# Will this change to a Trainium2 kernel pass its check?

The kernel runs 3 model parts in a row (internvit, dcn, santa) on the 8 cores of one Trainium2 chip. It is written with Tile and Bass and kept as a source tree under src/, which a build step joins into one file. The check builds it, runs it in the instruction-level simulator with the race detector on, and compares the outputs with a reference. The source before the change passes.

## The change

~~~diff
--- a/src/dcn/plan.py
+++ b/src/dcn/plan.py
@@ -3,12 +3,12 @@
 def buffers():
     return [
         Buf("dcn_bc0p1", [128, 2], F32, "load", "dcn_first"),
-        Buf("dcn_xT", [128, 8, 8, 64], BF16, "iv_up0", "dcn_first"),
+        Buf("dcn_xT", [128, 8, 8, 64], BF16, "iv_proj1", "dcn_first"),
         Buf("dcn_own", [128, 2, 8, 64], BF16, "dcn_first", "dcn_first"),
         Buf("dcn_hid1", [128, 2, 8, 64], BF16, "dcn_first", "dcn_deep3"),
-        Buf("dcn_hid1r", [128, 8, 2, 64], BF16, "iv_up0", "dcn_deep2"),
+        Buf("dcn_hid1r", [128, 8, 2, 64], BF16, "iv_proj1", "dcn_deep2"),
         Buf("dcn_x1", [128, 2, 8, 64], BF16, "dcn_first", "dcn_deep3"),
-        Buf("dcn_x1r", [128, 8, 2, 64], BF16, "iv_up0", "dcn_cross1"),
+        Buf("dcn_x1r", [128, 8, 2, 64], BF16, "iv_proj1", "dcn_cross1"),
         Buf("dcn_hid2", [128, 8, 64], BF16, "dcn_deep2", "dcn_deep3"),
         Buf("dcn_x2", [128, 16, 64], BF16, "dcn_cross1", "dcn_join"),
         Buf("dcn_c", [128, 16, 64], BF16, "dcn_cross1", "sa_norm"),
--- a/src/internvit/front.py
+++ b/src/internvit/front.py
@@ -24,32 +24,33 @@
     pairs = norm_in.turn_rows(env, turns)
     qkv.values(env, 0, mms)
     norm_in.spread(env, 1, pairs)
-    units.early_maxima()
     qkv.keys_queries(env, 1, mms)
-    qkv.values(env, 1, mms)
-    return units, mms
-def vectors(env, ring):
-    for page in (0, 1):
-        env.vectors.turn(page, ring)
-    proj.scaled_biases(env)
-    fold.bias(env, ring)
-    fold.gain(env)
-    for half in (0, 1):
-        proj.residual(env, half, ring)
+    units.early_maxima(0)
+    qkv.values(env, 1, mms, lambda: units.early_maxima(1))
+    return units
 def attention(env, units):
     sb = env.sb
     env.stream.enter("iv_attend0", 8)
     units.late_maxima()
-    first = Project(env, 0, units.row)
-    steps = {11: first.project, 12: first.center, 13: first.send}
+    first = Project(env, 0, units.plain)
+    steps = {
+        9: [
+            lambda: env.exchange.scatter(sb["iv_mixr0"][:], sb["iv_mixT"][:, 0]),
+            lambda: env.vectors.turn(0, units.plain),
+            lambda: env.vectors.turn(1, units.plain),
+        ],
+        10: [lambda: proj.scaled_biases(env), lambda: proj.residual(env, 0, units.plain)],
+        11: [lambda: fold.bias(env, units.plain), lambda: fold.gain(env), first.project],
+        12: [first.center],
+        13: [first.send],
+        14: [lambda: proj.residual(env, 1, units.plain)],
+    }
     for k in range(16):
         if k % 4 == 0 and k:
             env.stream.enter(f"iv_attend{k // 4}")
         units.slot(k)
-        if k == 8:
-            env.exchange.scatter(sb["iv_mixr0"][:], sb["iv_mixT"][:, 0])
-        if k in steps:
-            steps[k]()
+        for step in steps.get(k, []):
+            step()
     units.finish()
     env.exchange.scatter(sb["iv_mixr1"][:], sb["iv_mixT"][:, 1])
 
--- a/src/internvit/plan.py
+++ b/src/internvit/plan.py
@@ -45,10 +45,10 @@
     out += halves("iv_tmp", [128, 8, 64], F32, proj, finish)
     out += halves("iv_inv_m", [128, 2, 64], F32, proj, normed)
     out += halves("iv_h2", [128, 8, 64], BF16, proj, down)
-    out += halves("iv_h2all", [128, 8, 8, 64], BF16, ("load", "iv_up0"), up)
+    out += halves("iv_h2all", [128, 8, 8, 64], BF16, ("load", "iv_proj1"), up)
     out += halves("iv_hid", [128, 4, 512], BF16, up, down)
     out += halves("iv_part", [128, 8, 8, 64], BF16, down, ("iv_down1", "dcn_cross1"))
-    out += halves("iv_recv", [128, 8, 512], BF16, ("iv_up0", "iv_up0"), finish)
+    out += halves("iv_recv", [128, 8, 512], BF16, ("iv_proj1", "iv_proj1"), finish)
     out += halves("iv_yT", [128, 8, 64], BF16, finish, ("sa_norm", "sa_norm"))
     out += halves("iv_rows", [64, 1024], BF16, ("sa_norm", "sa_norm"), ("sa_finish", "sa_finish"))
     return out
--- a/src/internvit/qkv.py
+++ b/src/internvit/qkv.py
@@ -21,12 +21,14 @@
         for h in (0, 1):
             rows = slice(64 * h, 64 * h + 64)
             evac.biased(nc, "dve" if h else "act", sb[f"iv_{name}{h}"][0:64, tokens], ps[rows, :], bias[rows, :])
-def values(env, half, ring):
+def values(env, half, ring, between=None):
     nc, sb = env.nc, env.sb
     ps = ring.next([128, 4, 128])
     for i in range(4):
         t = 4 * half + i
         accumulate(nc, ps[:, i, :], [(sb["iv_hT"][:, c, t * 128 : (t + 1) * 128], sb["iv_wv"][:, c, :]) for c in range(CHUNKS)])
+        if between and i == 1:
+            between()
     out = sb["iv_v"][:, 4 * half : 4 * half + 4, :].rearrange("p t (g e) -> p t g e", e=64)
     for h in (0, 1):
         bias = repeat(sb["iv_bv"][:, 64 * h : 64 * h + 64], 1, 4)
--- a/src/internvit/scores.py
+++ b/src/internvit/scores.py
@@ -2,27 +2,28 @@
 from src.common.tokens import CUTS, pick
 from src.internvit.config import SCALE
 UNITS = [(0, 0), (0, 1), (1, 0), (1, 1)]
-AHEAD = 6
+AHEAD = 7
 class Attention:
     def __init__(self, env):
         self.env, self.nc, self.sb = env, env.nc, env.sb
-        self.plain, self.shifted = env.banks.ring(0, 1), env.banks.ring(2, 4)
-        self.mixed, self.row = env.banks.ring(6), env.banks.ring(7)
-        self.scores, self.acc = {}, {}
+        self.plain, self.shifted, self.mixed = env.banks.ring(0, 1), env.banks.ring(2, 4), env.banks.ring(6, 7)
+        self.scores, self.acc, self.rows = {}, {}, {}
     def row_maxima(self, u, i, b):
         half, h = UNITS[u]
         q, k, t = self.sb[f"iv_q{h}"], self.sb[f"iv_k{h}"], 4 * half + i
         ps = self.plain.next([128, 512])
         self.nc.tensor.matmul(ps[:], q[:, t * 128 : (t + 1) * 128], k[:, b * 512 : (b + 1) * 512], start=True, stop=True)
         softmax.row_max(self.nc, self.sb[f"iv_tops{u}"][:, i, b : b + 1], ps[:])
+    def least(self, u):
+        softmax.minus_max(self.nc, self.sb[f"iv_max{UNITS[u][1]}"][:, :, 64:65], self.sb[f"iv_tops{u}"][:])
+    def turn_maxima(self, u):
+        ps = self.rows[u] = self.plain.next([65, 4, 128])
+        for i in range(4):
+            self.nc.tensor.matmul(ps[:, i, :], self.sb[f"iv_max{UNITS[u][1]}"][:, i, :], self.env.consts.identity[:], start=True, stop=True)
     def shift(self, u):
         half, h = UNITS[u]
-        nc, top = self.nc, self.sb[f"iv_max{h}"]
-        softmax.minus_max(nc, top[:, :, 64:65], self.sb[f"iv_tops{u}"][:])
-        ps = self.row.next([65, 4, 128])
-        for i in range(4):
-            nc.tensor.matmul(ps[:, i, :], top[:, i, :], self.env.consts.identity[:], start=True, stop=True)
-        nc.scalar.copy(self.sb[f"iv_q{h}"][64:65, half * 512 : (half + 1) * 512], ps[64:65].rearrange("p i n -> p (i n)"))
+        ps = self.rows.pop(u)
+        self.nc.scalar.copy(self.sb[f"iv_q{h}"][64:65, half * 512 : (half + 1) * 512], ps[64:65].rearrange("p i n -> p (i n)"))
     def shifted_scores(self, slot):
         u, pair = divmod(slot, 4)
         half, h = UNITS[u]
@@ -51,19 +52,27 @@
         for first, n, row in CUTS[half]:
             out = self.sb["iv_mixT"][mine, half, :, first : first + n]
             self.nc.vector.tensor_mul(out, pick(acc[mine, :], half, first, n, row), pick(inv[mine, 0, :], half, first, n, row))
-    def early_maxima(self):
-        for u in (0, 1):
-            for i in range(4):
-                self.row_maxima(u, i, 0)
+    def early_maxima(self, u):
+        for i in range(4):
+            self.row_maxima(u, i, 0)
     def late_maxima(self):
         for i in range(4):
             self.row_maxima(0, i, 1)
+        self.least(0)
+        self.row_maxima(1, 0, 1)
+        self.turn_maxima(0)
         self.shift(0)
-        for i in range(2):
+        for i in (1, 2):
             self.row_maxima(1, i, 1)
         self.shifted_scores(0)
     def slot(self, k):
         self.weights(k)
+        if k % 4 == 2 and k < 14:
+            self.shift(k // 4 + 1)
+        if k % 4 == 1 and k > 4:
+            self.divide(k // 4 - 1)
+        if k % 4 == 1 and k < 13:
+            self.least(k // 4 + 1)
         if k < 15:
             self.shifted_scores(k + 1)
         u, i = divmod(k + AHEAD, 4)
@@ -72,10 +81,8 @@
                 self.row_maxima(u, i, b)
         if k:
             self.gather_values(k - 1)
-        if i == 0 and 1 <= u - 1 < 4:
-            self.shift(u - 1)
-        if k and k % 4 == 0:
-            self.divide(k // 4 - 1)
+        if k % 4 == 1 and k < 13:
+            self.turn_maxima(k // 4 + 1)
     def finish(self):
         self.gather_values(15)
         self.divide(3)
--- a/src/schedule.py
+++ b/src/schedule.py
@@ -22,7 +22,7 @@
 from src.santa import norm as sa_norm
 from src.santa import plan as sa_plan
 from src.santa import weights as sa_weights
-STAGES = ["load", "iv_norm", "iv_attend0", "iv_attend1", "iv_attend2", "iv_proj0", "iv_attend3", "iv_up0", "iv_proj1", "iv_down0"]
+STAGES = ["load", "iv_norm", "iv_attend0", "iv_attend1", "iv_attend2", "iv_proj0", "iv_attend3", "iv_proj1", "iv_up0", "iv_down0"]
 STAGES += ["iv_up1", "iv_finish0", "iv_down1", "dcn_first", "dcn_deep2", "dcn_cross1", "dcn_deep3", "dcn_join"]
 STAGES += ["sa_norm", "sa_up", "sa_down", "sa_finish"]
 LAYOUT = {"y0_0": (64, 1024), "y0_1": (64, 1024), "y1": (64, 2048), "y2": (24, 2048)}
@@ -40,11 +40,8 @@
         stack.enter_context(tc.manual_schedule(engines={ENG.PE, ENG.Activation, ENG.DVE}))
         setup(env)
         with env.exchange.open([sb["iv_mixr0"][:], sb["iv_mixr1"][:], sb["iv_h2all0"][:]], 3, "first"):
-            units, ring = front.keys_and_values(env)
-            front.vectors(env, ring)
-            dcn_first.bias_plus_one(env)
+            units = front.keys_and_values(env)
             front.attention(env, units)
-        env.stream.enter("iv_up0")
         landing = [sb[n][:] for n in ("iv_h2all1", "iv_recv0", "iv_recv1", "dcn_xT", "dcn_hid1r", "dcn_x1r")]
         with env.exchange.open(landing, 6, "second"):
             perceptron(env)
@@ -69,16 +66,18 @@
     env.stream.enter("iv_norm", 8)
 def perceptron(env):
     ring, small = env.banks.ring(0, 1, 2, 3, 4, 5), env.banks.ring(6, 7)
+    env.stream.enter("iv_up0", 4)
     second = front.Project(env, 1, small)
-    mlp.up(env, 0, ring, (0, 1))
     second.project()
+    mlp.up(env, 0, ring, (0,))
+    second.center()
+    mlp.up(env, 0, ring, (1,))
+    second.send()
     mlp.up(env, 0, ring, (2, 3))
-    second.center()
     env.stream.enter("iv_down0")
-    mlp.down(env, 0, ring, range(2))
-    second.send()
-    mlp.down(env, 0, ring, range(2, 8))
+    mlp.down(env, 0, ring)
     send_part(env, 0)
+    dcn_first.bias_plus_one(env)
     env.stream.enter("iv_up1")
     mlp.up(env, 1, ring)
     env.stream.enter("iv_finish0")
~~~

## Review

The diff swaps iv_up0 and iv_proj1 in STAGES, drops one env.stream.enter("iv_up0") and adds another with argument 4 in perceptron. Which lines of src use enter, the stream, STAGES and the plan's stage names?

~~~text
$ grep -rnE 'stream|STAGES|iv_up0|iv_proj1|iv_proj0' src
src/internvit/proj.py:22:        accumulate(nc, ps[:, m, :], [(env.stream.chunk("iv_wo", r)[:, m * 128 : (m + 1) * 128], sb[f"iv_mixr{half}"][:, r, :]) for r in range(8)])
src/internvit/mlp.py:9:        accumulate(nc, ps[:], [(env.stream.chunk("iv_wup", c)[:, m * 128 : (m + 1) * 128], h2[:, :, c, :]) for c in range(CHUNKS)])
src/internvit/mlp.py:16:        accumulate(nc, ps[:], [(env.stream.chunk("iv_wdown", k)[:, n * 128 : (n + 1) * 128], hid[:, k, :]) for k in range(4)])
src/internvit/front.py:7:        self.env.stream.enter(f"iv_proj{self.half}")
src/internvit/front.py:41:    env.stream.enter("iv_attend0", 8)
src/internvit/front.py:47:            env.stream.enter(f"iv_attend{k // 4}")
src/internvit/plan.py:21:        Buf("iv_lsb_a", [128, 8], F32, "load", "iv_proj1"),
src/internvit/plan.py:22:        Buf("iv_lsb_m", [128, 8], F32, "load", "iv_proj1"),
src/internvit/plan.py:36:    proj, up, down, finish = (("iv_proj0", "iv_proj1"), ("iv_up0", "iv_up1"), ("iv_down0", "iv_down1"), ("iv_finish0", "sa_norm"))
src/internvit/plan.py:48:    out += halves("iv_h2all", [128, 8, 8, 64], BF16, ("load", "iv_up0"), up)
src/internvit/plan.py:51:    out += halves("iv_recv", [128, 8, 512], BF16, ("iv_up0", "iv_up0"), finish)
src/internvit/fold.py:8:        accumulate(nc, ps[:, m : m + 1], [(env.stream.chunk("iv_wup", c)[:, m * 128 : (m + 1) * 128], sb["iv_bm"][:, c : c + 1]) for c in range(CHUNKS)])
src/internvit/fold.py:12:        w = env.stream.chunk("iv_wup", c)
src/internvit/weights.py:2:from src.common.stream import Weight
src/internvit/weights.py:10:        Weight("iv_wo", ins["internvit_w_o"], "iv_proj0", "iv_proj1"),
src/internvit/weights.py:11:        Weight("iv_wup", ins["internvit_w_up"], "iv_up0", "iv_up1", per=2),
src/schedule.py:25:STAGES = ["load", "iv_norm", "iv_attend0", "iv_attend1", "iv_attend2", "iv_proj0", "iv_attend3", "iv_up0", "iv_proj1", "iv_down0"]
src/schedule.py:26:STAGES += ["iv_up1", "iv_finish0", "iv_down1", "dcn_first", "dcn_deep2", "dcn_cross1", "dcn_deep3", "dcn_join"]
src/schedule.py:27:STAGES += ["sa_norm", "sa_up", "sa_down", "sa_finish"]
src/schedule.py:34:        bufs = consts.buffers(STAGES[0], STAGES[-1]) + vectors.buffers(STAGES[0], STAGES[-1])
src/schedule.py:37:        env = Env(tc, ins, outs, Arena(pool, STAGES, bufs), Banks(psum), LAYOUT)
src/schedule.py:38:        env.stream.add(iv_weights.first_loads(ins), weights)
src/schedule.py:47:        env.stream.enter("iv_up0")
src/schedule.py:52:        env.stream.enter("dcn_deep2")
src/schedule.py:57:    env.stream.enter("load", 8)
src/schedule.py:69:    env.stream.enter("iv_norm", 8)
src/schedule.py:77:    env.stream.enter("iv_down0")
src/schedule.py:82:    env.stream.enter("iv_up1")
src/schedule.py:84:    env.stream.enter("iv_finish0")
src/schedule.py:87:    env.stream.enter("iv_down1")
src/schedule.py:94:    env.stream.enter("dcn_first")
src/schedule.py:106:    env.stream.enter("dcn_cross1")
src/schedule.py:108:    env.stream.enter("dcn_deep3")
src/schedule.py:110:    env.stream.enter("dcn_join")
src/schedule.py:116:    env.stream.enter("sa_norm")
src/schedule.py:120:    env.stream.enter("sa_up")
src/schedule.py:122:    env.stream.enter("sa_down")
src/schedule.py:126:    env.stream.enter("sa_finish")
src/dcn/first.py:17:    accumulate(nc, ps[:], [(env.stream.chunk(weight, c)[:, m * 128 : (m + 1) * 128], sb["dcn_xT"][:, :, c, :]) for c in range(8)])
src/dcn/plan.py:6:        Buf("dcn_xT", [128, 8, 8, 64], BF16, "iv_up0", "dcn_first"),
(53 lines in all)
~~~

The list shows chunk readers for iv_wo, iv_wup and iv_wdown, Weight entries in weights.py naming stages, and fold.py lines 8 and 12 reading iv_wup. To follow chunk and enter from these callers, which definitions does src/common/stream.py hold?

~~~text
$ grep -rnE 'def |class |return |add_dep|wait|dma' src/common/stream.py
5:class Weight:
6:    def __init__(self, name, w, need, last, per=1):
10:    def buffers(self):
12:        return [Buf(f"{self.name}_{i}", shape, BF16, None, self.last, self.need) for i in range(self.k // 128 // self.per)]
13:    def loads(self):
17:class Stream:
18:    def __init__(self, env):
22:        self.waiting, self.per = [], {}
23:    def add(self, first, weights):
25:        self.waiting = first + [load for w in weights for load in w.loads()]
26:    def chunk(self, name, c):
28:        return self.env.sb[f"{name}_{c // per}"][:, c % per, :]
29:    def enter(self, stage, depth=2):
31:        now = [(self.env.sb[name][:], src) for name, src in self.waiting if born[name] == stage]
32:        self.waiting = [(name, src) for name, src in self.waiting if born[name] != stage]
35:    def issue(self, loads, depth, name):
40:                    nc.sync.wait_ge(*flying[-depth])
45:                nc.sync.dma_start(out=out, in_=src).then_inc(sem, 16)
~~~

The earlier list gave iv_wup the stages iv_up0 to iv_up1 and showed front.py entering iv_proj of each half. From those enter and chunk calls, how does the stream issue its loads, and in which order?

~~~text
$ cat -n src/common/stream.py | sed -n '1,70p'
1	from collections import Counter
2	from src.common.arena import Buf
3	from src.common.kinds import BF16
4	RING = 8
5	class Weight:
6	    def __init__(self, name, w, need, last, per=1):
7	        self.name, self.w, self.per = name, w, per
8	        self.k, self.n = w.shape
9	        self.need, self.last = need, last
10	    def buffers(self):
11	        shape = [128, self.per, self.n]
12	        return [Buf(f"{self.name}_{i}", shape, BF16, None, self.last, self.need) for i in range(self.k // 128 // self.per)]
13	    def loads(self):
14	        rows = 128 * self.per
15	        for i in range(self.k // rows):
16	            yield f"{self.name}_{i}", self.w[i * rows : (i + 1) * rows, :].rearrange("(c p) n -> p c n", p=128)
17	class Stream:
18	    def __init__(self, env):
19	        self.env = env
20	        self.sems = [env.tc.alloc_semaphore(f"stream{i}") for i in range(RING)]
21	        self.turn = 0
22	        self.waiting, self.per = [], {}
23	    def add(self, first, weights):
24	        self.per = {w.name: w.per for w in weights}
25	        self.waiting = first + [load for w in weights for load in w.loads()]
26	    def chunk(self, name, c):
27	        per = self.per[name]
28	        return self.env.sb[f"{name}_{c // per}"][:, c % per, :]
29	    def enter(self, stage, depth=2):
30	        born = self.env.sb.plan.born
31	        now = [(self.env.sb[name][:], src) for name, src in self.waiting if born[name] == stage]
32	        self.waiting = [(name, src) for name, src in self.waiting if born[name] != stage]
33	        if now:
34	            self.issue(now, depth, f"stream_{stage}")
35	    def issue(self, loads, depth, name):
36	        nc, counts, flying, done = self.env.nc, Counter(), [], {}
37	        with self.env.tc.tile_critical(name=name, done=done):
38	            for out, src in loads:
39	                if len(flying) >= depth:
40	                    nc.sync.wait_ge(*flying[-depth])
41	                sem = self.sems[self.turn % RING]
42	                self.turn += 1
43	                counts[sem.num] += 16
44	                flying.append((sem, counts[sem.num]))
45	                nc.sync.dma_start(out=out, in_=src).then_inc(sem, 16)
46	                done[flying[-1]] = [out]
~~~

The stream loads each weight at the stage the plan calls born, and Weight.buffers passes None as first, with last and need. That leaves the born stage to Arena. How does src/common/arena.py choose born and place bytes, and when does a later buffer wait for an earlier one?

~~~text
$ cat -n src/common/arena.py | sed -n '1,80p'
1	from src.common.kinds import size_of
2	ALIGN = 64
3	LIMIT = 207 * 1024
4	class Buf:
5	    def __init__(self, name, shape, dtype, first, last, need=None):
6	        self.name, self.shape, self.dtype, self.first, self.last, self.need = name, list(shape), dtype, first, last, need
7	    def bytes(self):
8	        n = size_of(self.dtype)
9	        for d in self.shape[1:]:
10	            n *= d
11	        return -(-n // ALIGN) * ALIGN
12	class Plan:
13	    def __init__(self, bufs, stages):
14	        self.at = {s: i for i, s in enumerate(stages)}
15	        self.stages = stages
16	        self.placed = []
17	        self.offset, self.born = {}, {}
18	        fixed = [b for b in bufs if b.first is not None]
19	        for b in sorted(fixed, key=lambda b: (-b.bytes(), self.at[b.first], b.name)):
20	            assert self.put(b, self.at[b.first]), f"arena: no room for {b.name}"
21	        for b in bufs:
22	            if b.first is None:
23	                assert any(self.put(b, s) for s in range(self.at[b.need] + 1)), f"arena: no room for weight {b.name}"
24	    def put(self, b, born):
25	        last = self.at[b.last]
26	        assert born <= last, b.name
27	        busy = sorted((o, o + n) for o, n, lo, hi in self.placed if lo <= last and born <= hi)
28	        spot = 0
29	        for start, end in busy:
30	            if spot + b.bytes() <= start:
31	                break
32	            spot = max(spot, end)
33	        if spot + b.bytes() > LIMIT:
34	            return False
35	        self.placed.append((spot, b.bytes(), born, last))
36	        self.offset[b.name], self.born[b.name] = spot, self.stages[born]
37	        return True
38	    def peak(self):
39	        return max(o + n for o, n, _, _ in self.placed)
40	class Arena:
41	    def __init__(self, pool, stages, bufs):
42	        self.pool = pool
43	        self.bufs = {b.name: b for b in bufs}
44	        assert len(self.bufs) == len(bufs), "two buffers of one name"
45	        self.plan = Plan(bufs, stages)
46	        self.tiles = {}
47	    def __getitem__(self, name):
48	        if name not in self.tiles:
49	            b = self.bufs[name]
50	            self.tiles[name] = self.pool.tile(b.shape, b.dtype, name=name, tag=name, offset=self.plan.offset[name])
51	        return self.tiles[name]
~~~

Arena tries stages in order for weights and shares offsets by declared lifetimes; those lines show no wait between sharers. The diff moves vectors.turn, scaled_biases, fold and residual to slots 9 to 14. What lifetimes do src/internvit/plan.py's buffers declare for that later work?

~~~text
$ cat -n src/internvit/plan.py | sed -n '1,56p'
1	from src.common.arena import Buf
2	from src.common.kinds import BF16, F32
3	def halves(name, shape, dtype, first, last):
4	    return [Buf(f"{name}{b}", shape, dtype, first[b], last[b]) for b in (0, 1)]
5	def buffers():
6	    out = [
7	        Buf("iv_h", [128, 4, 1024], BF16, "iv_norm", "iv_norm"),
8	        Buf("iv_stats", [128, 8, 2, 6], F32, "iv_norm", "iv_norm"),
9	        Buf("iv_mv", [128, 8, 2], F32, "iv_norm", "iv_norm"),
10	        Buf("iv_rstd", [128, 8, 2], F32, "iv_norm", "iv_norm"),
11	        Buf("iv_hT", [128, 8, 1024], BF16, "iv_norm", "iv_norm"),
12	        Buf("iv_wq", [128, 8, 128], BF16, "load", "iv_norm"),
13	        Buf("iv_wk", [128, 8, 128], BF16, "load", "iv_norm"),
14	        Buf("iv_wv", [128, 8, 128], BF16, "load", "iv_norm"),
15	        Buf("iv_bv", [128, 128], BF16, "load", "iv_norm"),
16	        Buf("iv_early_raw", [128, 18], BF16, "load", "iv_norm"),
17	        Buf("iv_early", [128, 18], F32, "load", "iv_norm"),
18	        Buf("iv_v", [128, 8, 256], BF16, "load", "iv_attend3"),
19	        Buf("iv_mixT", [128, 2, 8, 64], BF16, "iv_attend0", "iv_down0"),
20	        Buf("iv_own", [64, 2, 1024], BF16, "load", "iv_norm"),
21	        Buf("iv_lsb_a", [128, 8], F32, "load", "iv_proj1"),
22	        Buf("iv_lsb_m", [128, 8], F32, "load", "iv_proj1"),
23	        Buf("iv_bm", [128, 8], BF16, "iv_norm", "iv_norm"),
24	        Buf("iv_bup", [128, 4], F32, "iv_norm", "iv_up1"),
25	    ]
26	    out += [Buf(f"iv_tops{u}", [128, 4, 2], F32, "load", "iv_attend3") for u in range(4)]
27	    out += [Buf(f"iv_x{t}", [128, 1024], BF16, "load", "iv_norm") for t in range(8)]
28	    for h in (0, 1):
29	        out += [
30	            Buf(f"iv_q{h}", [128, 1024], BF16, "load", "iv_attend3"),
31	            Buf(f"iv_k{h}", [128, 1024], BF16, "load", "iv_attend3"),
32	            Buf(f"iv_pt{h}", [128, 8, 512], BF16, "iv_attend0", "iv_attend3"),
33	            Buf(f"iv_max{h}", [128, 4, 65], BF16, "load", "iv_attend3"),
34	            Buf(f"iv_inv{h}", [128, 2, 512], F32, "iv_attend0", "iv_attend3"),
35	        ]
36	    proj, up, down, finish = (("iv_proj0", "iv_proj1"), ("iv_up0", "iv_up1"), ("iv_down0", "iv_down1"), ("iv_finish0", "sa_norm"))
37	    normed = ("iv_attend3", "iv_down0")
38	    out += halves("iv_mixr", [128, 8, 64], BF16, ("load", "load"), proj)
39	    out += halves("iv_xb", [128, 8, 64], F32, ("iv_norm", "iv_norm"), normed)
40	    out += halves("iv_xbb", [128, 8, 64], F32, ("iv_norm", "iv_norm"), normed)
41	    out += halves("iv_x1", [128, 8, 64], BF16, proj, normed)
42	    out += halves("iv_x1b", [128, 8, 64], F32, proj, finish)
43	    out += halves("iv_c", [128, 8, 64], BF16, proj, normed)
44	    out += halves("iv_sq", [128, 8, 64], BF16, proj, normed)
45	    out += halves("iv_tmp", [128, 8, 64], F32, proj, finish)
46	    out += halves("iv_inv_m", [128, 2, 64], F32, proj, normed)
47	    out += halves("iv_h2", [128, 8, 64], BF16, proj, down)
48	    out += halves("iv_h2all", [128, 8, 8, 64], BF16, ("load", "iv_up0"), up)
49	    out += halves("iv_hid", [128, 4, 512], BF16, up, down)
50	    out += halves("iv_part", [128, 8, 8, 64], BF16, down, ("iv_down1", "dcn_cross1"))
51	    out += halves("iv_recv", [128, 8, 512], BF16, ("iv_up0", "iv_up0"), finish)
52	    out += halves("iv_yT", [128, 8, 64], BF16, finish, ("sa_norm", "sa_norm"))
53	    out += halves("iv_rows", [64, 1024], BF16, ("sa_norm", "sa_norm"), ("sa_finish", "sa_finish"))
54	    return out
~~~

The plan ends iv_own (line 20) and iv_bm (line 23) at iv_norm and starts iv_mixT at iv_attend0. Slots 9 to 14 come later. Which lines of src read or write iv_own, iv_bm, iv_lsb_a, iv_lsb_m, iv_mixT and iv_xb?

~~~text
$ grep -rnE 'iv_own|iv_bm|iv_lsb|iv_mixT|iv_xb|iv_bup|def (residual|scaled_biases|bias|gain|turn|send|project|center)|residual\(|turn\(' src
src/internvit/proj.py:7:def scaled_biases(env):
src/internvit/proj.py:9:    nc.vector.tensor_mul(sb["iv_lsb_a"][:], vec.cols("internvit_ls_a"), vec.cols("internvit_b_o"))
src/internvit/proj.py:10:    nc.vector.tensor_mul(sb["iv_lsb_m"][:], vec.cols("internvit_ls_m"), vec.cols("internvit_b_down"))
src/internvit/proj.py:11:def residual(env, half, ring):
src/internvit/proj.py:15:        turn(env, ps[:, c, :], sb["iv_own"][:, half, c * 128 : (c + 1) * 128])
src/internvit/proj.py:16:    nc.vector.tensor_add(sb[f"iv_xb{half}"][:], ps[:], repeat(sb["iv_lsb_a"][:], 2, OWN))
src/internvit/proj.py:17:    nc.gpsimd.tensor_add(sb[f"iv_xbb{half}"][:], sb[f"iv_xb{half}"][:], repeat(sb["iv_lsb_m"][:], 2, OWN))
src/internvit/proj.py:18:def project(env, half, ring):
src/internvit/proj.py:25:    nc.vector.tensor_add(sb[f"iv_x1{half}"][:], tmp[:], sb[f"iv_xb{half}"][:])
src/internvit/proj.py:26:    nc.gpsimd.tensor_add(sb[f"iv_x1b{half}"][:], tmp[:], sb[f"iv_xbb{half}"][:])
src/internvit/proj.py:31:    def center(self):
src/internvit/norm_in.py:11:def center(env, t):
src/internvit/norm_in.py:20:def turn_rows(env, ring):
src/internvit/norm_in.py:24:            turn(env, pairs[c // 2][:, c % 2, i * 128 : (i + 1) * 128], env.sb["iv_h"][:, i, c::CHUNKS])
src/internvit/mlp.py:10:        evac.gelu(env, sb[f"iv_hid{half}"][:, m, :], ps[:], sb["iv_bup"][:, m : m + 1])
src/internvit/front.py:6:    def project(self):
src/internvit/front.py:10:    def center(self):
src/internvit/front.py:12:    def send(self):
src/internvit/front.py:33:        env.vectors.turn(page, ring)
src/internvit/front.py:38:        proj.residual(env, half, ring)
src/internvit/front.py:50:            env.exchange.scatter(sb["iv_mixr0"][:], sb["iv_mixT"][:, 0])
src/internvit/front.py:54:    env.exchange.scatter(sb["iv_mixr1"][:], sb["iv_mixT"][:, 1])
src/internvit/plan.py:19:        Buf("iv_mixT", [128, 2, 8, 64], BF16, "iv_attend0", "iv_down0"),
src/internvit/plan.py:20:        Buf("iv_own", [64, 2, 1024], BF16, "load", "iv_norm"),
src/internvit/plan.py:21:        Buf("iv_lsb_a", [128, 8], F32, "load", "iv_proj1"),
src/internvit/plan.py:22:        Buf("iv_lsb_m", [128, 8], F32, "load", "iv_proj1"),
src/internvit/plan.py:23:        Buf("iv_bm", [128, 8], BF16, "iv_norm", "iv_norm"),
src/internvit/plan.py:24:        Buf("iv_bup", [128, 4], F32, "iv_norm", "iv_up1"),
src/internvit/plan.py:39:    out += halves("iv_xb", [128, 8, 64], F32, ("iv_norm", "iv_norm"), normed)
src/internvit/plan.py:40:    out += halves("iv_xbb", [128, 8, 64], F32, ("iv_norm", "iv_norm"), normed)
src/internvit/fold.py:3:def bias(env, ring):
src/internvit/fold.py:5:    nc.vector.tensor_copy(sb["iv_bm"][:], vec.cols("internvit_b_m"))
src/internvit/fold.py:8:        accumulate(nc, ps[:, m : m + 1], [(env.stream.chunk("iv_wup", c)[:, m * 128 : (m + 1) * 128], sb["iv_bm"][:, c : c + 1]) for c in range(CHUNKS)])
src/internvit/fold.py:9:    nc.vector.tensor_add(sb["iv_bup"][:], ps[:], vec.cols("internvit_b_up"))
src/internvit/fold.py:10:def gain(env):
src/internvit/finish.py:17:        turn(env, ps[:, c, :], sb[f"iv_yT{half}"][:, c, :])
src/internvit/weights.py:27:            env.nc.gpsimd.dma_start(out=env.sb["iv_own"][first : first + n, b, :], in_=x[ds(me * n + row, n), :])
src/internvit/scores.py:52:            out = self.sb["iv_mixT"][mine, half, :, first : first + n]
src/schedule.py:89:def send_part(env, half):
src/dcn/first.py:12:def bias_plus_one(env):
(50 lines in all)
~~~

proj.py line 15 reads iv_own in residual, which now runs at slots 10 and 14, and fold.py line 8 uses iv_bm; both lifetimes end at iv_norm. arena.py line 50 gives pool.tile an explicit offset. How does the library treat a tile whose offset overlaps an older tile that is read later?

~~~text
$ grep -rnE 'offset.*(overlap|release|reus|wait|live)|overlap.*(tile|release|wait|offset)|(release|cycle|deadlock).*(tile|slot|order)|def tile\(' lib/concourse
(library or docs, not printed)
~~~

The grep pointed to lib/concourse/tile_autobufs.py line 3614, a message about overlapping live tiles, and to the tile definition at tile_rust.pyi lines 111 and 220. Under what conditions does the check near line 3614 refuse a placement, and does it apply to tiles placed at explicit offsets?

~~~text
$ cat -n lib/concourse/tile_autobufs.py | sed -n '3556,3630p'
(library or docs, not printed)
~~~

Lines 3592 to 3619 state that autobufs refuses to place a tile over one still to be accessed; they did not show whether that covers explicit offsets. Arena passes offset to pool.tile. What does the stub at tile_rust.pyi line 111, which the library grep named, say of an explicit offset, of waiting for an older overlapping tile, and of release?

~~~text
$ cat -n lib/concourse/tile_rust.pyi | sed -n '78,157p'
(library or docs, not printed)
~~~

The stub at tile_rust.pyi line 128 shows only that offset is optional, not what an overlap does. By plan.py, iv_own ends at iv_norm, while residual for half 1 reads it at slot 14, after project for half 0 writes iv_x10 at slot 11. What do the pages in docs say of offset, overlapping tiles and release?

~~~text
$ grep -rnE 'offset=|explicit offset|fixed offset|overlapp?ing tile|last (use|access|read) of|slot wait|after (its|the) release|released? (when|after|at|once)|share(s|d)? bytes' docs
(library or docs, not printed)
~~~

The docs grep pointed to docs/trainium-docs/programming-models/02-tile.md lines 48 to 65: tiles placed with offset= can lie on common bytes, and the first write of such a tile waits for the last use of tiles written before it on its bytes. For iv_own read at slot 14 after an overlapping write at slot 11, what do these lines say happens: a wait, a cycle, or an unordered access?

~~~text
$ cat -n docs/trainium-docs/programming-models/02-tile.md | sed -n '46,66p'
(library or docs, not printed)
~~~

Line 48 of 02-tile.md says that, where tiles placed with offset= overlap, the first write of one waits for the last use of those written before it on its bytes; line 62 names a compile deadlock for a single instruction that takes input from one tile and puts output into a second tile sharing its bytes. Following residual in src/internvit/proj.py: which lines read iv_own there, and which tiles does project write?

~~~text
$ cat -n src/internvit/proj.py | sed -n '1,50p'
1	from src.common.kinds import BF16, repeat
2	from src.common.matmul import accumulate
3	from src.common.norms import ColumnNorm
4	from src.common.tokens import OWN
5	from src.common.transpose import turn
6	from src.internvit.config import CHUNKS, EPS
7	def scaled_biases(env):
8	    nc, sb, vec = env.nc, env.sb, env.vectors
9	    nc.vector.tensor_mul(sb["iv_lsb_a"][:], vec.cols("internvit_ls_a"), vec.cols("internvit_b_o"))
10	    nc.vector.tensor_mul(sb["iv_lsb_m"][:], vec.cols("internvit_ls_m"), vec.cols("internvit_b_down"))
11	def residual(env, half, ring):
12	    nc, sb = env.nc, env.sb
13	    ps = ring.next([128, CHUNKS, OWN], BF16)
14	    for c in range(CHUNKS):
15	        turn(env, ps[:, c, :], sb["iv_own"][:, half, c * 128 : (c + 1) * 128])
16	    nc.vector.tensor_add(sb[f"iv_xb{half}"][:], ps[:], repeat(sb["iv_lsb_a"][:], 2, OWN))
17	    nc.gpsimd.tensor_add(sb[f"iv_xbb{half}"][:], sb[f"iv_xb{half}"][:], repeat(sb["iv_lsb_m"][:], 2, OWN))
18	def project(env, half, ring):
19	    nc, sb, vec = env.nc, env.sb, env.vectors
20	    ps = ring.next([128, CHUNKS, OWN])
21	    for m in range(CHUNKS):
22	        accumulate(nc, ps[:, m, :], [(env.stream.chunk("iv_wo", r)[:, m * 128 : (m + 1) * 128], sb[f"iv_mixr{half}"][:, r, :]) for r in range(8)])
23	    tmp = sb[f"iv_tmp{half}"]
24	    nc.vector.tensor_mul(tmp[:], ps[:], vec.spread("internvit_ls_a", OWN))
25	    nc.vector.tensor_add(sb[f"iv_x1{half}"][:], tmp[:], sb[f"iv_xb{half}"][:])
26	    nc.gpsimd.tensor_add(sb[f"iv_x1b{half}"][:], tmp[:], sb[f"iv_xbb{half}"][:])
27	class Norm:
28	    def __init__(self, env, half, ring):
29	        x1, c, sq, inv, self.h2 = (env.sb[f"iv_{n}{half}"][:] for n in ("x1", "c", "sq", "inv_m", "h2"))
30	        self.columns = ColumnNorm(env, x1, ring.next([128, 2, OWN]), inv, c, sq, EPS)
31	    def center(self):
32	        self.columns.mean()
33	        self.columns.squares()
34	    def scale(self):
35	        self.columns.variance()
36	        self.columns.scale(self.h2)
~~~

The lines showed that residual reads iv_own through turn (line 15) and project writes iv_tmp and iv_x1 on the vector queue (lines 24 and 25); the engine of turn was not shown. The remaining question for the run is whether the overlap of iv_own with attention-stage tiles becomes a cycle of waits.

## Verdict

1. The diff moves residual from vectors, ahead of attention, to slots 10 and 14. proj.py line 15 reads iv_own there, but plan.py line 20 still ends iv_own at iv_norm.
2. arena.py line 27 therefore lets tiles of later stages take its bytes. From plan.py, iv_hT, iv_h2all0 and iv_h fill 16384+8192+8192=32768, so iv_own likely lies at 32768 to 36864. From iv_proj0 to iv_attend3 those bytes are likely free, so the 1024-byte tiles iv_c0, iv_sq0 and iv_x10 (stages iv_proj0 to iv_attend3) likely fit there. The DCN, SANTA, constant and weight lists were not read, so exact offsets stay open.
3. Before, each iv_own read preceded these writes in program order. Now project at slot 11 writes iv_x10 (proj.py line 25) and center follows at slot 12, while residual for half 1 reads iv_own at slot 14.
4. Tile's page (02-tile.md line 48) makes an overlapping first write wait for the older tile's last use. schedule.py line 40 fixes the order of PE, Activation and DVE. The DVE write at slot 11 would wait for a slot 14 read, likely on PE behind the mean of iv_x10: a cycle, not a race.
5. Still open: iv_bm's lifetime (plan.py line 23) against fold.bias at slot 11; the born stage of iv_wup before fold; PSUM rings with AHEAD 7; stream order of iv_up0 before iv_proj1. The first weighs most: deadlock.

Forecast: deadlock.

## The check

~~~text
tile_stack_internvit_dcn_santa.py: 43 modules, 1173 lines
E   concourse.bass_interp.DeadlockException: Deadlock detected!
E   Tile dcn_wc1_14_1120 (needed by I-5471, InstRemoteWaitInc from src/common/stream.py:37) is waiting for a slot of tag 'dcn_wc1_14' (without tag= or offset=, a tile's tag is its name) of pool 'arena' (bufs=1); live tiles on the bytes of that tag's free slots: iv_wo_3_133, iv_wo_4_134, iv_wo_5_135.
E   Tile dcn_wc1_15_1121 (needed by I-5472, InstRemoteWaitInc from src/common/stream.py:37) is waiting for a slot of tag 'dcn_wc1_15' (without tag= or offset=, a tile's tag is its name) of pool 'arena' (bufs=1); live tiles on the bytes of that tag's free slots: iv_wo_5_135, iv_wo_6_136, iv_wo_7_137.
E   Tile dcn_wc1_13_1119 (needed by I-5470, InstRemoteWaitInc from src/common/stream.py:37) is waiting for a slot of tag 'dcn_wc1_13' (without tag= or offset=, a tile's tag is its name) of pool 'arena' (bufs=1); live tiles on the bytes of that tag's free slots: iv_wo_1_131, iv_wo_2_132, iv_wo_3_133.
E   Tile dcn_wd3_3_1383 (needed by I-5489, InstRemoteWaitInc from src/common/stream.py:37) is waiting for a slot of tag 'dcn_wd3_3' (without tag= or offset=, a tile's tag is its name) of pool 'arena' (bufs=1); live tiles on the bytes of that tag's free slots: iv_wup_1_139, iv_wup_2_140, iv_wup_3_141.
E   Tile dcn_wd3_2_1382 (needed by I-5488, InstRemoteWaitInc from src/common/stream.py:37) is waiting for a slot of tag 'dcn_wd3_2' (without tag= or offset=, a tile's tag is its name) of pool 'arena' (bufs=1); live tiles on the bytes of that tag's free slots: iv_wo_7_137, iv_wup_0_138, iv_wup_1_139.
E   Tile dcn_wd3_7_1460 (needed by I-5501, InstRemoteWaitInc from src/common/stream.py:37) is waiting for a slot of tag 'dcn_wd3_7' (without tag= or offset=, a tile's tag is its name) of pool 'arena' (bufs=1); live tiles on the bytes of that tag's free slots: iv_wdown_1_143, iv_wdown_2_144, iv_wdown_3_145.
E   Tile dcn_wd3_6_1459 (needed by I-5500, InstRemoteWaitInc from src/common/stream.py:37) is waiting for a slot of tag 'dcn_wd3_6' (without tag= or offset=, a tile's tag is its name) of pool 'arena' (bufs=1); live tiles on the bytes of that tag's free slots: iv_wdown_0_142, iv_wdown_1_143, iv_wup_3_141.
E   Tile sa_wup_7_1535 (needed by I-5512, InstRemoteWaitInc from src/common/stream.py:37) is waiting for a slot of tag 'sa_wup_7' (without tag= or offset=, a tile's tag is its name) of pool 'arena' (bufs=1); live tiles on the bytes of that tag's free slots: dcn_wc0_0_150, dcn_wc0_1_151.
E   Tile sa_wup_8_1536 (needed by I-5513, InstRemoteWaitInc from src/common/stream.py:37) is waiting for a slot of tag 'sa_wup_8' (without tag= or offset=, a tile's tag is its name) of pool 'arena' (bufs=1); live tiles on the bytes of that tag's free slots: dcn_wc0_1_151.
E   Tile sa_wup_6_1534 (needed by I-5511, InstRemoteWaitInc from src/common/stream.py:37) is waiting for a slot of tag 'sa_wup_6' (without tag= or offset=, a tile's tag is its name) of pool 'arena' (bufs=1); live tiles on the bytes of that tag's free slots: dcn_wc0_0_150.
E   Tile sa_wup_2_1530 (needed by I-5507, InstRemoteWaitInc from src/common/stream.py:37) is waiting for a slot of tag 'sa_wup_2' (without tag= or offset=, a tile's tag is its name) of pool 'arena' (bufs=1); live tiles on the bytes of that tag's free slots: dcn_wd1_0_146, iv_wdown_3_145.
E   Tile sa_wup_4_1532 (needed by I-5509, InstRemoteWaitInc from src/common/stream.py:37) is waiting for a slot of tag 'sa_wup_4' (without tag= or offset=, a tile's tag is its name) of pool 'arena' (bufs=1); live tiles on the bytes of that tag's free slots: dcn_wd1_1_147.
E   Tile sa_wup_3_1531 (needed by I-5508, InstRemoteWaitInc from src/common/stream.py:37) is waiting for a slot of tag 'sa_wup_3' (without tag= or offset=, a tile's tag is its name) of pool 'arena' (bufs=1); live tiles on the bytes of that tag's free slots: dcn_wd1_0_146, dcn_wd1_1_147.
E   Tile sa_wup_13_1709 (needed by I-5522, InstRemoteWaitInc from src/common/stream.py:37) is waiting for a slot of tag 'sa_wup_13' (without tag= or offset=, a tile's tag is its name) of pool 'arena' (bufs=1); live tiles on the bytes of that tag's free slots: dcn_wd2_1_155, dcn_wd2_2_156.
E   Tile sa_wup_14_1710 (needed by I-5523, InstRemoteWaitInc from src/common/stream.py:37) is waiting for a slot of tag 'sa_wup_14' (without tag= or offset=, a tile's tag is its name) of pool 'arena' (bufs=1); live tiles on the bytes of that tag's free slots: dcn_wd2_2_156, dcn_wd2_3_157.
E   Tile sa_wup_15_1711 (needed by I-5524, InstRemoteWaitInc from src/common/stream.py:37) is waiting for a slot of tag 'sa_wup_15' (without tag= or offset=, a tile's tag is its name) of pool 'arena' (bufs=1); live tiles on the bytes of that tag's free slots: dcn_wd2_3_157, dcn_wd2_4_158.
E   Tile sa_wdown_1_1713 (needed by I-5526, InstRemoteWaitInc from src/common/stream.py:37) is waiting for a slot of tag 'sa_wdown_1' (without tag= or offset=, a tile's tag is its name) of pool 'arena' (bufs=1); live tiles on the bytes of that tag's free slots: dcn_wd2_6_160, dcn_wd2_7_161, dcn_wd2_8_162.
E   Tile sa_wdown_4_1716 (needed by I-5529, InstRemoteWaitInc from src/common/stream.py:37) is waiting for a slot of tag 'sa_wdown_4' (without tag= or offset=, a tile's tag is its name) of pool 'arena' (bufs=1); live tiles on the bytes of that tag's free slots: dcn_wd2_12_166, dcn_wd2_13_167, dcn_wd2_14_168.
E   Tile sa_wdown_0_1712 (needed by I-5525, InstRemoteWaitInc from src/common/stream.py:37) is waiting for a slot of tag 'sa_wdown_0' (without tag= or offset=, a tile's tag is its name) of pool 'arena' (bufs=1); live tiles on the bytes of that tag's free slots: dcn_wd2_4_158, dcn_wd2_5_159, dcn_wd2_6_160.
E   Tile sa_wup_12_1708 (needed by I-5521, InstRemoteWaitInc from src/common/stream.py:37) is waiting for a slot of tag 'sa_wup_12' (without tag= or offset=, a tile's tag is its name) of pool 'arena' (bufs=1); live tiles on the bytes of that tag's free slots: dcn_wd2_0_154, dcn_wd2_1_155.
E   Tile sa_wup_11_1707 (needed by I-5520, InstRemoteWaitInc from src/common/stream.py:37) is waiting for a slot of tag 'sa_wup_11' (without tag= or offset=, a tile's tag is its name) of pool 'arena' (bufs=1); live tiles on the bytes of that tag's free slots: dcn_wd2_0_154.
E   Tile sa_wdown_2_1714 (needed by I-5527, InstRemoteWaitInc from src/common/stream.py:37) is waiting for a slot of tag 'sa_wdown_2' (without tag= or offset=, a tile's tag is its name) of pool 'arena' (bufs=1); live tiles on the bytes of that tag's free slots: dcn_wd2_10_164, dcn_wd2_8_162, dcn_wd2_9_163.
E   Tile sa_wdown_3_1715 (needed by I-5528, InstRemoteWaitInc from src/common/stream.py:37) is waiting for a slot of tag 'sa_wdown_3' (without tag= or offset=, a tile's tag is its name) of pool 'arena' (bufs=1); live tiles on the bytes of that tag's free slots: dcn_wd2_10_164, dcn_wd2_11_165, dcn_wd2_12_166.
E   Tile dcn_wc1_12_1118 (needed by I-5469, InstRemoteWaitInc from src/common/stream.py:37) is wa
~~~

## Finding the cause

The printed part of the run shows a scheduler deadlock but not whether iv_own is in it: later weights wait for iv_wo, iv_wup and other weights. Which check.log lines name iv_own, iv_bm, or the attention-stage tiles waiting for a slot?

~~~text
$ grep -rnE 'iv_own|iv_bm|Tile iv_|waiting for the|stuck|blocked|cycle' check.log
28232:E   Tile iv_x10_1032 (needed by I-1033, InstTensorTensor from src/internvit/proj.py:25) is waiting for a slot of tag 'iv_x10' (without tag= or offset=, a tile's tag is its name) of pool 'arena' (bufs=1); live tiles on the bytes of that tag's free slots: iv_own_406.
~~~

Line 28232 of check.log says iv_x10, needed by proj.py line 25, waits for a slot on bytes where iv_own is live; iv_bm does not appear among those lines. That settles the first wait. The diff also enters iv_up0 before the second project: how does src/schedule.py order the stages, loads and exchanges that follow?

~~~text
$ cat -n src/schedule.py | sed -n '25,100p'
25	STAGES = ["load", "iv_norm", "iv_attend0", "iv_attend1", "iv_attend2", "iv_proj0", "iv_attend3", "iv_proj1", "iv_up0", "iv_down0"]
26	STAGES += ["iv_up1", "iv_finish0", "iv_down1", "dcn_first", "dcn_deep2", "dcn_cross1", "dcn_deep3", "dcn_join"]
27	STAGES += ["sa_norm", "sa_up", "sa_down", "sa_finish"]
28	LAYOUT = {"y0_0": (64, 1024), "y0_1": (64, 1024), "y1": (64, 2048), "y2": (24, 2048)}
29	def run(tc, ins, outs):
30	    with ExitStack() as stack:
31	        pool = stack.enter_context(tc.tile_pool(name="arena", bufs=1))
32	        psum = stack.enter_context(tc.tile_pool(name="banks", bufs=1, space=PSUM))
33	        weights = iv_weights.weights(ins) + dcn_weights.weights(ins) + sa_weights.weights(ins)
34	        bufs = consts.buffers(STAGES[0], STAGES[-1]) + vectors.buffers(STAGES[0], STAGES[-1])
35	        bufs += iv_plan.buffers() + dcn_plan.buffers() + sa_plan.buffers()
36	        bufs += [b for w in weights for b in w.buffers()]
37	        env = Env(tc, ins, outs, Arena(pool, STAGES, bufs), Banks(psum), LAYOUT)
38	        env.stream.add(iv_weights.first_loads(ins), weights)
39	        sb = env.sb
40	        stack.enter_context(tc.manual_schedule(engines={ENG.PE, ENG.Activation, ENG.DVE}))
41	        setup(env)
42	        with env.exchange.open([sb["iv_mixr0"][:], sb["iv_mixr1"][:], sb["iv_h2all0"][:]], 3, "first"):
43	            units = front.keys_and_values(env)
44	            front.attention(env, units)
45	        landing = [sb[n][:] for n in ("iv_h2all1", "iv_recv0", "iv_recv1", "dcn_xT", "dcn_hid1r", "dcn_x1r")]
46	        with env.exchange.open(landing, 6, "second"):
47	            perceptron(env)
48	            dcn_columns(env)
49	        env.stream.enter("dcn_deep2")
50	        with env.exchange.open([sb["sa_hall"][:], sb["sa_recv"][:]] + env.outputs.landing("y0_0", "y0_1", "y1", "y2"), 6, "third"):
51	            santa(env, *dcn_tokens(env))
52	def setup(env):
53	    env.tables.use(LN_EXP)
54	    env.stream.enter("load", 8)
55	    iv_weights.early_columns(env)
56	    qkv.prepare(env)
57	    for page, prefix, names in (
58	        (0, "internvit", iv_config.VECTORS),
59	        (0, "dcn", dcn_config.VECTORS),
60	        (1, "dcn", dcn_config.MORE_VECTORS),
61	        (1, "santa", sa_config.VECTORS),
62	    ):
63	        for v in names:
64	            env.vectors.load(page, f"{prefix}_{v}", env.ins[f"{prefix}_{v}"][:], env.nc.gpsimd)
65	    iv_weights.own_rows(env)
66	    env.stream.enter("iv_norm", 8)
67	def perceptron(env):
68	    ring, small = env.banks.ring(0, 1, 2, 3, 4, 5), env.banks.ring(6, 7)
69	    env.stream.enter("iv_up0", 4)
70	    second = front.Project(env, 1, small)
71	    second.project()
72	    mlp.up(env, 0, ring, (0,))
73	    second.center()
74	    mlp.up(env, 0, ring, (1,))
75	    second.send()
76	    mlp.up(env, 0, ring, (2, 3))
77	    env.stream.enter("iv_down0")
78	    mlp.down(env, 0, ring)
79	    send_part(env, 0)
80	    dcn_first.bias_plus_one(env)
81	    env.stream.enter("iv_up1")
82	    mlp.up(env, 1, ring)
83	    env.stream.enter("iv_finish0")
84	    finish.total(env, 0, small)
85	    env.exchange.gather(env.sb["dcn_xT"][:], env.sb["iv_yT0"][:], "R p c t -> S p R c t")
86	    env.stream.enter("iv_down1")
87	    mlp.down(env, 1, ring)
88	def send_part(env, half):
89	    env.exchange.scatter(env.sb[f"iv_recv{half}"][:], env.sb[f"iv_part{half}"][:].rearrange("p s n t -> p s (n t)"))
90	def dcn_columns(env):
91	    ring = env.banks.ring(0, 1, 2, 3, 4, 5)
92	    sb = env.sb
93	    env.stream.enter("dcn_first")
94	    dcn_first.fold(env, "dcn_wd1")
95	    dcn_first.fold(env, "dcn_wc0")
96	    dcn_first.own_columns(env)
97	    dcn_first.deep(env, ring)
98	    env.exchange.scatter(sb["dcn_hid1r"][:], sb["dcn_hid1"][:], "R p j S t -> S p R j t")
99	    dcn_first.cross(env, ring)
100	    env.exchange.scatter(sb["dcn_x1r"][:], sb["dcn_x1"][:], "R p j S t -> S p R j t")
~~~

The slot wait of iv_x10 on iv_own stands in check.log line 28232. Weights with iv_wo bytes under them also wait in the printed message. Which weights, needs and last stages does src/internvit/weights.py list, and where are iv_own's first loads issued?

~~~text
$ cat -n src/internvit/weights.py | sed -n '1,40p'
1	from src.common.kinds import ds, repeat
2	from src.common.stream import Weight
3	from src.common.tokens import CUTS
4	def first_loads(ins):
5	    x = [(f"iv_x{t}", ins["internvit_x"][t * 128 : (t + 1) * 128, :]) for t in range(8)]
6	    w = [(f"iv_w{n}", ins[f"internvit_w_{n}"][:, :].rearrange("(p c) n -> p c n", c=8)) for n in "kqv"]
7	    return x[:4] + w + x[4:]
8	def weights(ins):
9	    return [
10	        Weight("iv_wo", ins["internvit_w_o"], "iv_proj0", "iv_proj1"),
11	        Weight("iv_wup", ins["internvit_w_up"], "iv_up0", "iv_up1", per=2),
12	        Weight("iv_wdown", ins["internvit_w_down"], "iv_down0", "iv_down1"),
13	    ]
14	def early_columns(env):
15	    nc, ins, raw = env.nc, env.ins, env.sb["iv_early_raw"]
16	    for i, n in enumerate(("g_a", "b_a")):
17	        nc.scalar.dma_start(out=raw[:, 8 * i : 8 * i + 8], in_=ins[f"internvit_{n}"][:].rearrange("(p c) -> p c", c=8))
18	    for i, n in enumerate(("b_k", "b_q")):
19	        nc.scalar.dma_start(out=raw[:, 16 + i : 17 + i], in_=ins[f"internvit_{n}"][:].unsqueeze(1))
20	    nc.scalar.dma_start(out=env.sb["iv_bv"][:], in_=repeat(ins["internvit_b_v"][:], 0, 128))
21	    nc.vector.tensor_copy(env.sb["iv_early"][:], raw[:])
22	def own_rows(env):
23	    me = env.rank.on(env.nc.gpsimd)
24	    x = env.ins["internvit_x"]
25	    for b in (0, 1):
26	        for first, n, row in CUTS[b]:
27	            env.nc.gpsimd.dma_start(out=env.sb["iv_own"][first : first + n, b, :], in_=x[ds(me * n + row, n), :])
~~~

The diff places first.project at slot 11 and residual for half 1 at slot 14. In src/internvit/front.py as changed, in which order do fold, project, center, send and residual come, and which stage is entered at each?

~~~text
$ cat -n src/internvit/front.py | sed -n '1,58p'
1	from src.internvit import fold, norm_in, proj, qkv
2	from src.internvit.scores import Attention
3	class Project:
4	    def __init__(self, env, half, ring):
5	        self.env, self.half, self.ring = env, half, ring
6	    def project(self):
7	        self.env.stream.enter(f"iv_proj{self.half}")
8	        proj.project(self.env, self.half, self.ring)
9	        self.norm = proj.Norm(self.env, self.half, self.ring)
10	    def center(self):
11	        self.norm.center()
12	    def send(self):
13	        self.norm.scale()
14	        sb, half = self.env.sb, self.half
15	        self.env.exchange.gather(sb[f"iv_h2all{half}"][:], sb[f"iv_h2{half}"][:], "R p c t -> S p R c t")
16	def keys_and_values(env):
17	    turns, mms = env.banks.ring(2, 3, 4, 5), env.banks.ring(6, 7)
18	    units = Attention(env)
19	    norm_in.normalize(env, 0)
20	    pairs = norm_in.turn_rows(env, turns)
21	    norm_in.spread(env, 0, pairs)
22	    norm_in.normalize(env, 1)
23	    qkv.keys_queries(env, 0, mms)
24	    pairs = norm_in.turn_rows(env, turns)
25	    qkv.values(env, 0, mms)
26	    norm_in.spread(env, 1, pairs)
27	    qkv.keys_queries(env, 1, mms)
28	    units.early_maxima(0)
29	    qkv.values(env, 1, mms, lambda: units.early_maxima(1))
30	    return units
31	def attention(env, units):
32	    sb = env.sb
33	    env.stream.enter("iv_attend0", 8)
34	    units.late_maxima()
35	    first = Project(env, 0, units.plain)
36	    steps = {
37	        9: [
38	            lambda: env.exchange.scatter(sb["iv_mixr0"][:], sb["iv_mixT"][:, 0]),
39	            lambda: env.vectors.turn(0, units.plain),
40	            lambda: env.vectors.turn(1, units.plain),
41	        ],
42	        10: [lambda: proj.scaled_biases(env), lambda: proj.residual(env, 0, units.plain)],
43	        11: [lambda: fold.bias(env, units.plain), lambda: fold.gain(env), first.project],
44	        12: [first.center],
45	        13: [first.send],
46	        14: [lambda: proj.residual(env, 1, units.plain)],
47	    }
48	    for k in range(16):
49	        if k % 4 == 0 and k:
50	            env.stream.enter(f"iv_attend{k // 4}")
51	        units.slot(k)
52	        for step in steps.get(k, []):
53	            step()
54	    units.finish()
55	    env.exchange.scatter(sb["iv_mixr1"][:], sb["iv_mixT"][:, 1])
~~~

The lines showed project at slot 11 (front.py line 43), residual for half 1 at slot 14 (line 46) and iv_up0 entered before the second project (schedule.py lines 69 to 71); whether that entry blocks was not shown. Do the declared lifetimes of iv_own and iv_bm, extended to these slots, make the build and run pass?

check.log line 28232 says that iv_x10, written at proj.py line 25, waits for bytes on which iv_own is live. plan.py line 20 ends iv_own at iv_norm, so Plan.put (arena.py line 27) gave iv_x10, born at iv_proj0, some of those bytes. The change moved residual for half 1 to slot 14 (front.py line 46), after first.project at slot 11 (line 43), without extending the lifetime. Tile makes the first write of iv_x10 wait for the last read of iv_own, which proj.py line 15 issues at slot 14; with the engine order held by schedule.py line 40, that read likely stands behind work that needs iv_x10. Later weights likely wait as a consequence. iv_bm (plan.py line 23) also ended at iv_norm although fold.bias now uses it at slot 11.

~~~diff
--- a/src/internvit/plan.py
+++ b/src/internvit/plan.py
@@ -17,10 +17,10 @@
         Buf("iv_early", [128, 18], F32, "load", "iv_norm"),
         Buf("iv_v", [128, 8, 256], BF16, "load", "iv_attend3"),
         Buf("iv_mixT", [128, 2, 8, 64], BF16, "iv_attend0", "iv_down0"),
-        Buf("iv_own", [64, 2, 1024], BF16, "load", "iv_norm"),
+        Buf("iv_own", [64, 2, 1024], BF16, "load", "iv_attend3"),
         Buf("iv_lsb_a", [128, 8], F32, "load", "iv_proj1"),
         Buf("iv_lsb_m", [128, 8], F32, "load", "iv_proj1"),
-        Buf("iv_bm", [128, 8], BF16, "iv_norm", "iv_norm"),
+        Buf("iv_bm", [128, 8], BF16, "iv_norm", "iv_attend2"),
         Buf("iv_bup", [128, 4], F32, "iv_norm", "iv_up1"),
     ]
     out += [Buf(f"iv_tops{u}", [128, 4, 2], F32, "load", "iv_attend3") for u in range(4)]
~~~

The kernel will likely build and pass: iv_x10 and the other tiles of iv_proj0 to iv_attend3 get bytes apart from iv_own, so the slot wait should disappear. The remaining risk is the loads entered at iv_up0 before the second project, which likely just wait for iv_wo.

~~~text
tile_stack_internvit_dcn_santa.py: 43 modules, 1173 lines
Relative error of output 0 in the simulator: 3.241e-03
Relative error of output 1 in the simulator: 5.237e-03
Relative error of output 2 in the simulator: 5.907e-03
1 passed
~~~

The fix was run again with one part left out at a time (lines of the changed kernel):
- src/internvit/plan.py:20: needed; without it: E   concourse.bass_interp.DeadlockException: Deadlock detected!
- src/internvit/plan.py:23: not needed, the check passes without it.

What is left of the fix, which passes:

~~~diff
--- a/src/internvit/plan.py
+++ b/src/internvit/plan.py
@@ -17,7 +17,7 @@
         Buf("iv_early", [128, 18], F32, "load", "iv_norm"),
         Buf("iv_v", [128, 8, 256], BF16, "load", "iv_attend3"),
         Buf("iv_mixT", [128, 2, 8, 64], BF16, "iv_attend0", "iv_down0"),
-        Buf("iv_own", [64, 2, 1024], BF16, "load", "iv_norm"),
+        Buf("iv_own", [64, 2, 1024], BF16, "load", "iv_attend3"),
         Buf("iv_lsb_a", [128, 8], F32, "load", "iv_proj1"),
         Buf("iv_lsb_m", [128, 8], F32, "load", "iv_proj1"),
         Buf("iv_bm", [128, 8], BF16, "iv_norm", "iv_norm"),
~~~

## Why

The change moved `proj.residual` for half 1 to slot 14 (src/internvit/front.py line 46), so in program order `iv_own` is read after `first.project` writes `iv_x10` at slot 11. src/internvit/plan.py line 20 still ended `iv_own` at `iv_norm`, and `Plan.put` in src/common/arena.py gave `iv_x10` some of the bytes of `iv_own`. The build stopped with a deadlock; check.log line 28232 shows `iv_x10`, needed by proj.py line 25, waiting for a slot on bytes where `iv_own` is live. Extending `iv_own` to `iv_attend3` alone passes, and without it the deadlock returns; the edit to `iv_bm` was not needed. The runs do not isolate which instructions close the cycle.

In these versions, the build held where the declared last stage of `iv_own` covered its last read, and deadlocked where that read came after the write of `iv_x10` on shared bytes.

Read before the verdict: src/common/stream.py:1-70, src/common/arena.py:1-80, src/internvit/plan.py:1-56, lib/concourse/tile_autobufs.py:3556-3630, lib/concourse/tile_rust.pyi:78-157, docs/trainium-docs/programming-models/02-tile.md:46-66, src/internvit/proj.py:1-50.
